# Will this change to a Trainium2 kernel pass its check?

The kernel runs 3 model parts in a row (beit, qwen317, starcoder3) on the 8 cores of one Trainium2 chip. It is written with Tile and Bass and kept as a source tree under src/, which a build step joins into one file. The check builds it, runs it in the instruction-level simulator with the race detector on, and compares the outputs with a reference. The source before the change passes.

## The change

~~~diff
--- a/src/beit/up.py
+++ b/src/beit/up.py
@@ -3,12 +3,12 @@
 from src.common import groups, stream, turn, unfold
 from src.common.core import ACTF
 from src.common.order import after
-def begin(k, n, g, w):
+def rows(k, n):
     if n >= 2:
         k.dve.wait_ge(k.s["mm"], UP_GROUP[n - 2] + 1)
-    (u, place), slot = PLACE[n], n % 2
-    at = place * 128
-    unfold.emit(k, k["fc"][:, slot], k[f"fr{u}"][:, :, at : at + 128], KT, f"x.g{u}", 16)
+    u, place = PLACE[n]
+    unfold.emit(k, k["fc"][:, n % 2], k[f"fr{u}"][:, :, place * 128 : place * 128 + 128], KT, f"x.g{u}", 16)
+def begin(k, n, g, w):
     groups.begin(k, g)
     out = groups.pair(k, g)[:, 0:HID]
     if n == 0:
@@ -25,11 +25,12 @@
     sem, _ = groups.free(g)
     after(k.act.activation(out=k["hid"][:, n % 2, :], in_=out, func=ACTF.Gelu_apprx_tanh), k.s["mm"], g + 1).then_inc(k.s[sem], 2)
 def emit(k, n, g, w):
+    rows(k, n)
     begin(k, n, g, w)
     half(k, n, g, 1)
 def turn_hidden(k, n, g, v):
     sem, value = groups.free(g)
     k.pe.wait_ge(k.s[sem], value + 2)
     turn.emit(k, v, k["hidT"][:, n % 2].rearrange("p b t -> p (b t)"), k["hid"][:, n % 2, :], KH)
-UP_GROUP = (0, 2, 4, 5, 18)
+UP_GROUP = (0, 1, 4, 6, 18)
 
--- a/src/qwen317/gate_up.py
+++ b/src/qwen317/gate_up.py
@@ -21,5 +21,5 @@
     sem, value = groups.free(g)
     k.pe.wait_ge(k.s[sem], value + 2)
     turn.emit(k, v, k["qhidT"][:, j, half * 3 : half * 3 + 3, :].rearrange("p b t -> p (b t)"), k["qhid"][:, half, :], 3)
-QKV_GROUP = (6, 9)
+QKV_GROUP = (5, 9)
 
--- a/src/timeline/beit.py
+++ b/src/timeline/beit.py
@@ -64,30 +64,30 @@
         if n == 3:
             mid.total(k, 1, 1)
     consts.table(k, ACTF.Gelu_apprx_tanh)
+    up.rows(k, 0)
+    up.begin(k, 0, 0, 0)
     mid.gather(k, 1, 1, 0)
+    up.half(k, 0, 0, 1)
 def beit_ffn(k):
-    up.emit(k, 0, 0, 0)
     mix.flip(k, 4)
     oproj.emit(k, 4)
+    up.emit(k, 1, 1, 1)
     up.turn_hidden(k, 0, 0, 10)
     mid.total(k, 2, 2)
-    down.emit(k, 0, 1, 10, 5)
-    up.emit(k, 1, 2, 1)
+    down.emit(k, 0, 2, 10, 5)
+    up.turn_hidden(k, 1, 1, 11)
     mid.mean(k, 2, 2)
-    up.turn_hidden(k, 1, 2, 11)
+    down.emit(k, 1, 3, 11, 6)
     mid.gather(k, 2, 2, 1)
-    down.emit(k, 1, 3, 11, 6)
     hand_over(k, 0, 3)
     q_in.mean(k, 0, 3)
     q_in.gather(k, 0, 3, 1)
     hand_over(k, 1, 4)
+    up.rows(k, 2)
     up.begin(k, 2, 4, 2)
     q_in.mean(k, 1, 4)
     up.half(k, 2, 4, 1)
     q_in.gather(k, 1, 4, 2)
-    up.emit(k, 3, 5, 3)
-    consts.table(k, ACTF.Exp)
-    up.turn_hidden(k, 2, 4, 12)
 def hand_over(k, j, u):
     out.total(k, j, u, True)
     q_in.stats(k, j, u)
--- a/src/timeline/qwen317.py
+++ b/src/timeline/qwen317.py
@@ -6,18 +6,21 @@
 from src.starcoder3 import ln_in as s_in
 from src.timeline.outputs import collected
 def qwen_attention(k):
-    q_qkv.matmul(k, 0, 6, 4)
-    q_qkv.rotate(k, 0, 6)
-    down.emit(k, 2, 7, 12, 7)
+    q_qkv.matmul(k, 0, 5, 3)
+    q_qkv.rotate(k, 0, 5)
+    up.emit(k, 3, 6, 4)
+    consts.table(k, ACTF.Exp)
     q_qkv.scale(k, 0)
-    up.turn_hidden(k, 3, 5, 13)
-    q_qkv.turn_rows(k, 0, 14)
-    q_scores.matmul(k, 0, 8, 14)
-    q_scores.exp(k, 0, 8)
+    up.turn_hidden(k, 2, 4, 12)
+    q_qkv.turn_rows(k, 0, 13)
+    q_scores.matmul(k, 0, 7, 13)
+    q_scores.exp(k, 0, 7)
+    down.emit(k, 2, 8, 12, 7)
+    up.turn_hidden(k, 3, 6, 14)
     out.collect(k, 0, 3)
     out.collect(k, 1, 4)
     q_qkv.matmul(k, 1, 9, 5)
-    q_mix.divide(k, 0, 8)
+    q_mix.divide(k, 0, 7)
     q_qkv.rotate(k, 1, 9)
     q_mix.emit(k, 0, 15, 10)
     q_qkv.scale(k, 1)
@@ -33,7 +36,7 @@
     q_oproj.emit(k, 1, 0, 14, 15, 10)
     q_oproj.emit(k, 1, 1, 14, 16, 11)
     mid.gather(k, 3, 5, 2)
-    down.emit(k, 3, 17, 13, 12)
+    down.emit(k, 3, 17, 14, 12)
     q_mid.total(k, 0, 6)
     q_mid.mean(k, 0, 6)
     q_mid.gather(k, 0, 6, 3)
~~~

## Review

The diff renumbers groups, w values and turn values over src/beit/up.py, src/qwen317/gate_up.py, src/timeline/beit.py and src/timeline/qwen317.py. The question is which files define and use groups.free, groups.begin, UP_GROUP, QKV_GROUP and the unfold helper over the whole of src.

~~~text
$ grep -rnE 'UP_GROUP|QKV_GROUP|def (free|begin|pair|emit|take|load)\(|unfold\.emit|\(GROUP|^[A-Z_]+ = \(' src
src/main.py:3:EIGHT = ("core_a", "core_b", "hbm")
src/starcoder3/down.py:3:def emit(k, j, h, g, v, q):
src/starcoder3/config.py:5:HALVES = (0, 1, 0)
src/starcoder3/plan.py:5:FAR = ("x.s3g0", "x.s3g1") + tuple("x.s3s" + n for n in THIRDS) + tuple("x.y2c" + n for n in THIRDS)
src/starcoder3/up.py:7:    unfold.emit(k, k[f"sc{j}"][:], k[f"sr{j}"][:], KT, f"x.s3g{j}", 16)
src/starcoder3/up.py:8:def emit(k, j, g, w, steps=range(KT)):
src/starcoder3/out.py:6:def emit(k, j, h, u):
src/qwen317/down.py:4:def emit(k, j, h, g, v, q, steps=range(KH)):
src/qwen317/mix.py:12:def emit(k, j, v, g):
src/qwen317/tables.py:3:def load(k, queue):
src/qwen317/tables.py:6:def emit(k):
src/qwen317/plan.py:12:SEMS = ("n.cs", "n.rot", "n.act", "n.dv", "n.pl", "n.ex", "n.pn")
src/qwen317/plan.py:13:FAR = ("x.q0", "x.q1", "x.qs0", "x.qs1", "x.qf0", "x.qf1", "x.y1")
src/qwen317/qkv.py:8:    unfold.emit(k, k[f"qc{j}"][:], k[f"qr{j}"][:], KT, f"x.q{j}", 16)
src/qwen317/gate_up.py:7:    k.dve.wait_ge(k.s["mm"], QKV_GROUP[j] + 1)
src/qwen317/gate_up.py:8:    unfold.emit(k, k[f"qc{j}"][:], k[f"qr{j}"][:], KT, f"x.qf{j}", 16)
src/qwen317/gate_up.py:9:def emit(k, j, half, g, w):
src/qwen317/gate_up.py:24:QKV_GROUP = (6, 9)
src/qwen317/oproj.py:4:def emit(k, j, h, gm, g, q):
src/schedule.py:47:SENDS = (5, 5)
src/common/turn.py:13:def emit(k, v, dst, src, blocks):
src/common/groups.py:3:def pair(k, g):
src/common/groups.py:5:def free(g):
src/common/groups.py:7:def begin(k, g):
src/common/order.py:2:RING = ("r0", "r1", "r2")
src/common/consts.py:4:SEMS = ("c.dve", "c.pool")
src/common/consts.py:10:def emit(k):
src/common/vectors.py:9:COLS = ("beit_g_a", "beit_b_a")
src/common/vectors.py:12:SEMS = ("c.ga", "c.vec", "c.vec2", "c.row", "c.row2", "c.gqk")
src/common/unfold.py:3:def emit(k, dst, every, blocks, recv, count):
src/beit/down.py:4:def emit(k, n, g, v, q):
src/beit/mix.py:10:def emit(k, n):
src/beit/config.py:6:ORDER = (3, 4, 0, 1, 2)
src/beit/config.py:7:UNITS = ((3, 1), (4, 1), (0, 2), (2, 1))
src/beit/config.py:8:PLACE = ((0, 0), (1, 0), (2, 0), (2, 1), (3, 0))
src/beit/plan.py:15:SEMS = ("c.x0", "c.x1", "c.x2", "c.x3", "c.x4", "c.xo", "c.pb", "l.dv", "l.pl", "l.act", "l.pe", "l.ev", "l.fold", "q.pe", "a.sc", "a.mx", "a.av", "a.dv", "a.t1", "a.me", "a.op", "o.pl")
src/beit/ln_in.py:7:def load(k, queue, tiles):
src/beit/up.py:6:def begin(k, n, g, w):
src/beit/up.py:8:        k.dve.wait_ge(k.s["mm"], UP_GROUP[n - 2] + 1)
src/beit/up.py:11:    unfold.emit(k, k["fc"][:, slot], k[f"fr{u}"][:, :, at : at + 128], KT, f"x.g{u}", 16)
(48 lines in all)
~~~

The grep named src/common/groups.py and src/common/unfold.py as the helpers, and QKV_GROUP's one user at src/qwen317/gate_up.py:7. The listing was cut at 40 of 48 lines. Question: what does unfold.emit wait on and copy with, since up.rows now runs it ahead of groups.begin?

~~~text
$ cat -n src/common/unfold.py | sed -n '1,40p'
1	from src.common.core import CORES
2	from src.common.order import after
3	def emit(k, dst, every, blocks, recv, count):
4	    src = every.rearrange("p r (k t) -> p k r t", k=blocks)
5	    i = k.dve.tensor_copy(out=dst.rearrange("p k (r t) -> p k r t", r=CORES), in_=src)
6	    after(i, k.s[recv], count).then_inc(k.s["uf"], 1)
~~~

The grep named src/common/groups.py:3-7 for pair, free and begin, which the renumbered groups go through. Question: which banks does group g use, and which semaphore and value does begin wait for?

~~~text
$ cat -n src/common/groups.py | sed -n '1,60p'
1	from src.common.order import RING
2	USED = 7
3	def pair(k, g):
4	    return k.ps[g % 3]
5	def free(g):
6	    return RING[g % 3], 2 * (USED + g // 3)
7	def begin(k, g):
8	    sem, value = free(g)
9	    k.pe.wait_ge(k.s[sem], value)
10	def tokens(k, outs, lhs, rhs, kt, first=True, before=None, steps=None):
11	    for i in steps or range(kt):
12	        if before:
13	            before(i)
14	        for n, out in enumerate(outs):
15	            last = k.pe.matmul(out, lhs(i), rhs(i, n), start=first and i == 0, stop=i == kt - 1)
16	    if i == kt - 1:
17	        last.then_inc(k.s["mm"], 1)
18	def add_row(k, out, row):
19	    k.pe.matmul(out, k["ones"][:, 0:128], row, start=True, stop=False)
~~~

unfold.py:3-6 showed a DVE tensor_copy that waits on recv and adds 1 to uf; groups.py showed bank g % 3, wait value 2 * (7 + g // 3), and mm rising once per token group. Question: what does src/beit/up.py wait on for uf and for w?

~~~text
$ cat -n src/beit/up.py | sed -n '1,40p'
1	from src.beit.config import HID, KH, KT, PLACE
2	from src.beit.plan import W_UP
3	from src.common import groups, stream, turn, unfold
4	from src.common.core import ACTF
5	from src.common.order import after
6	def begin(k, n, g, w):
7	    if n >= 2:
8	        k.dve.wait_ge(k.s["mm"], UP_GROUP[n - 2] + 1)
9	    (u, place), slot = PLACE[n], n % 2
10	    at = place * 128
11	    unfold.emit(k, k["fc"][:, slot], k[f"fr{u}"][:, :, at : at + 128], KT, f"x.g{u}", 16)
12	    groups.begin(k, g)
13	    out = groups.pair(k, g)[:, 0:HID]
14	    if n == 0:
15	        k.pe.wait_ge(k.s["c.row2"], 32)
16	    groups.add_row(k, out, k["row_beit_b_up"][:])
17	    k.pe.wait_ge(k.s["uf"], w + 1)
18	    half(k, n, g, 0)
19	def half(k, n, g, part):
20	    out, slot = groups.pair(k, g)[:, 0:HID], n % 2
21	    before = (lambda kt: [stream.need(k, W_UP[kt // 4 * 2 + c]) for c in range(2)]) if n == 0 else None
22	    groups.tokens(k, [out], lambda kt: k["fc"][:, slot, kt, :], lambda kt, _: k["b_wup"][:, kt, :], KT, False, before, range(part * 4, part * 4 + 4))
23	    if part == 0:
24	        return
25	    sem, _ = groups.free(g)
26	    after(k.act.activation(out=k["hid"][:, n % 2, :], in_=out, func=ACTF.Gelu_apprx_tanh), k.s["mm"], g + 1).then_inc(k.s[sem], 2)
27	def emit(k, n, g, w):
28	    begin(k, n, g, w)
29	    half(k, n, g, 1)
30	def turn_hidden(k, n, g, v):
31	    sem, value = groups.free(g)
32	    k.pe.wait_ge(k.s[sem], value + 2)
33	    turn.emit(k, v, k["hidT"][:, n % 2].rearrange("p b t -> p (b t)"), k["hid"][:, n % 2, :], KH)
34	UP_GROUP = (0, 2, 4, 5, 18)
~~~

unfold.py:6 adds 1 to uf on DVE for each unfold, and the diff adds up.rows(k, 2) directly ahead of up.begin(k, 2, 4, 2), moves up.emit for n = 3 behind qkv matmul 0 and swaps their w values 3 and 4. Question: who waits on uf, and where are the stream loads named?

~~~text
$ grep -rnE '"uf"|"fc"|"hid"|"hidT"|stream\.|"tn"|def turn|"mm"' src
src/starcoder3/down.py:5:        stream.need_tail(k, h, KH)
src/starcoder3/down.py:12:    parts.pack(k, ps, ("mm", g + 1), sem, q)
src/starcoder3/plan.py:15:    return stream.blocks(k["s_wup"], k.ins["starcoder3_w_up"].rearrange("(k p) n -> p k n", p=128), KT, 2, HID, HID)
src/starcoder3/plan.py:18:    return stream.blocks(k["s_wdn"][:, :, c], k.ins["starcoder3_w_down"].rearrange("(k p) n -> p k n", p=128)[:, :, c], KH, 1, 1024, 1024)
src/starcoder3/up.py:15:        k.pe.wait_ge(k.s["uf"], w + 1)
src/starcoder3/up.py:16:    before = (lambda kt: stream.need(k, W_UP[kt // 2])) if j == 0 else None
src/starcoder3/up.py:22:        after(k.act.activation(out=k["shid"][:, j, n, :], in_=out, func=ACTF.Gelu_apprx_tanh), k.s["mm"], g + 1).then_inc(k.s[sem], 1)
src/starcoder3/up.py:23:def turn_hidden(k, j, half, g, v):
src/qwen317/down.py:7:            stream.need(k, load)
src/qwen317/down.py:17:    parts.pack(k, ps, ("mm", g + 1), sem, q)
src/qwen317/mix.py:28:    i.then_inc(k.s["mm"], 1)
src/qwen317/mix.py:30:    after(k.dve.tensor_copy(out=k["qmixT"][:, j, :], in_=ps[:, 0:256]), k.s["mm"], g + 1).then_inc(k.s[sem], 2)
src/qwen317/plan.py:28:        out += stream.blocks(k["q_wqkv"][:, :, at : at + w], weight(k, name), KT, step, w)
src/qwen317/plan.py:29:    return out + stream.blocks(k["q_wo"], weight(k, "o"), HEADS, HEADS, D, 512)
src/qwen317/plan.py:31:    gate, up = (stream.blocks(k[dst], weight(k, name), KT, 2, HID, HID) for dst, name in (("q_wg", "gate"), ("q_wu", "up")))
src/qwen317/plan.py:35:        out += stream.blocks(k["q_wdn"][:, :, c], down[:, :, c], KH, 1, 1024, 1024)
src/qwen317/plan.py:36:    return stream.guarded(out, guards)
src/qwen317/scores.py:14:    i.then_inc(k.s["mm"], 1)
src/qwen317/scores.py:16:    after(k.dve.tensor_reduce(out=k["qnm"][:, j, :], in_=s, axis=AX.X, op=ALU.max, negate=True), k.s["mm"], g + 1).then_inc(k.s["n.ex"], 1)
src/qwen317/qkv.py:12:            stream.need(k, load)
src/qwen317/qkv.py:13:    k.pe.wait_ge(k.s["uf"], w + 1)
src/qwen317/qkv.py:20:    after(k.act.copy(out=raw, in_=ps[:, 0:512]), k.s["mm"], g + 1).then_inc(act, 1)
src/qwen317/qkv.py:41:def turn_rows(k, j, v):
src/qwen317/gate_up.py:7:    k.dve.wait_ge(k.s["mm"], QKV_GROUP[j] + 1)
src/qwen317/gate_up.py:11:    k.pe.wait_ge(k.s["uf"], w + 1)
src/qwen317/gate_up.py:12:    before = (lambda kt: [stream.need(k, W_GU[kt // 2 * 2 + n]) for n in range(2)]) if j == 0 and half == 0 else None
src/qwen317/gate_up.py:17:    after(k.act.activation(out=k["qsil"][:, half, :], in_=ps[:, 0:HALF], func=ACTF.Silu), k.s["mm"], g + 1).then_inc(k.s[sem], 1)
src/qwen317/gate_up.py:20:def turn_hidden(k, j, half, g, v):
src/qwen317/oproj.py:7:            stream.need(k, load)
src/qwen317/oproj.py:15:    parts.pack(k, ps, ("mm", g + 1), sem, q)
src/schedule.py:29:    first = stream.issue(k, first, beit.loads(k)[4:] + qwen.loads(k), 4)
src/schedule.py:31:    first = stream.issue(k, first, qwen.loads_ffn(k, {0: [("a.op", 5), ("x.q1", 16)], 16: [("mm", 20), ("x.qf1", 16)]}), 5)
src/schedule.py:32:    stream.issue(k, first, star.loads(k), 5)
src/schedule.py:33:    stream.tail(k, [star.loads_down(k, h) for h in range(3)], [("mm", 26), ("x.s3g1", 16)])
src/common/arena.py:28:def turn_bank(k, n):
src/common/groups.py:17:        last.then_inc(k.s["mm"], 1)
src/common/order.py:4:SHARED = RING + ("mm", "tp", "tb", "uf", "ow.pe", "ow.dv", "ow.pl") + tuple(f"ls{n}" for n in range(PARTS)) + ("hs0", "hs1")
src/common/unfold.py:6:    after(i, k.s[recv], count).then_inc(k.s["uf"], 1)
src/common/norms.py:6:TABLE = [("st6", (128, 3, 18), F32), ("mv", (128, 3, 2), F32), ("sq", (128, 3), F32), ("ms", (128, 6), F32), ("mm", (128, 6), F32), ("ve", (128, 3), F32),
src/common/norms.py:30:    ps, mm = arena.own_bank(k, STATS, STATS + 2 * n), k["mm"]
(61 lines in all)
~~~

The listing shows that up.py:17 waits for uf >= w + 1, and the grep shows that qkv.py:13 does likewise, so w is to be compared with the DVE unfold order. Hazards: uf order, ring r0-r2 reuse, turn count v, fc and hidT slot reuse, PE order. Question: what does the rest of src/timeline/qwen317.py call, with which w, g and v?

~~~text
$ cat -n src/timeline/qwen317.py | sed -n '1,66p'
1	from src.beit import down, mid, out, up
2	from src.common import consts
3	from src.common.core import ACTF
4	from src.qwen317 import down as q_down, gate_up, mid as q_mid, mix as q_mix, oproj as q_oproj, out as q_out
5	from src.qwen317 import qkv as q_qkv, scores as q_scores
6	from src.starcoder3 import ln_in as s_in
7	from src.timeline.outputs import collected
8	def qwen_attention(k):
9	    q_qkv.matmul(k, 0, 6, 4)
10	    q_qkv.rotate(k, 0, 6)
11	    down.emit(k, 2, 7, 12, 7)
12	    q_qkv.scale(k, 0)
13	    up.turn_hidden(k, 3, 5, 13)
14	    q_qkv.turn_rows(k, 0, 14)
15	    q_scores.matmul(k, 0, 8, 14)
16	    q_scores.exp(k, 0, 8)
17	    out.collect(k, 0, 3)
18	    out.collect(k, 1, 4)
19	    q_qkv.matmul(k, 1, 9, 5)
20	    q_mix.divide(k, 0, 8)
21	    q_qkv.rotate(k, 1, 9)
22	    q_mix.emit(k, 0, 15, 10)
23	    q_qkv.scale(k, 1)
24	    q_oproj.emit(k, 0, 0, 10, 11, 8)
25	    q_qkv.turn_rows(k, 1, 16)
26	    q_scores.matmul(k, 1, 12, 16)
27	    q_scores.exp(k, 1, 12)
28	    q_oproj.emit(k, 0, 1, 10, 13, 9)
29	    mid.total(k, 3, 5)
30	    q_mix.divide(k, 1, 12)
31	    q_mix.emit(k, 1, 17, 14)
32	    mid.mean(k, 3, 5)
33	    q_oproj.emit(k, 1, 0, 14, 15, 10)
34	    q_oproj.emit(k, 1, 1, 14, 16, 11)
35	    mid.gather(k, 3, 5, 2)
36	    down.emit(k, 3, 17, 13, 12)
37	    q_mid.total(k, 0, 6)
38	    q_mid.mean(k, 0, 6)
39	    q_mid.gather(k, 0, 6, 3)
40	    q_mid.total(k, 1, 7)
41	    up.begin(k, 4, 18, 6)
42	    q_mid.mean(k, 1, 7)
43	    up.half(k, 4, 18, 1)
44	    q_mid.gather(k, 1, 7, 3)
45	    up.turn_hidden(k, 4, 18, 18)
46	    gate_up.rows(k, 0)
47	    down.emit(k, 4, 19, 18, 13)
48	    consts.table(k, ACTF.Silu)
49	def qwen_ffn(k):
50	    gate_up.emit(k, 0, 0, 20, 7)
51	    gate_up.rows(k, 1)
52	    gate_up.emit(k, 0, 1, 21, 7)
53	    gate_up.turn_hidden(k, 0, 0, 20, 19)
54	    gate_up.emit(k, 1, 0, 22, 8)
55	    gate_up.turn_hidden(k, 0, 1, 21, 20)
56	    q_down.emit(k, 0, 0, 23, 20, 14)
57	    q_down.emit(k, 0, 1, 24, 20, 15)
58	    gate_up.turn_hidden(k, 1, 0, 22, 21)
59	    for n in (2, 3):
60	        out.total(k, n, n + 6, False)
61	        out.collect(k, n, n + 6)
62	    gate_up.emit(k, 1, 1, 25, 8)
63	    q_out.total(k, 0, 10)
64	    s_in.stats(k, 0, 10)
65	    gate_up.turn_hidden(k, 1, 1, 25, 22)
66	    s_in.mean(k, 0, 10)
~~~

The greps listed src/qwen317/qkv.py:8, 12, 13 and 20 as an unfold, a stream.need, a uf wait and an ACT copy after mm g + 1, for the matmul that the diff moves ahead of up.emit 3. Question: where is the unfold emitted, who frees the group's bank, and what do scale and turn_rows wait on?

~~~text
$ cat -n src/qwen317/qkv.py | sed -n '1,60p'
1	from src.common import groups, stream, turn, unfold
2	from src.common.core import ACTF, ALU
3	from src.common.order import after
4	from src.qwen317.config import DH, EPS, KT, SCALE
5	from src.qwen317.plan import W_QKV
6	DV = 7
7	def matmul(k, j, g, w):
8	    unfold.emit(k, k[f"qc{j}"][:], k[f"qr{j}"][:], KT, f"x.q{j}", 16)
9	    groups.begin(k, g)
10	    if j == 0:
11	        for load in W_QKV:
12	            stream.need(k, load)
13	    k.pe.wait_ge(k.s["uf"], w + 1)
14	    groups.tokens(k, [groups.pair(k, g)[:, 0:512]], lambda kt: k[f"qc{j}"][:, kt, :], lambda kt, _: k["q_wqkv"][:, kt, :], KT)
15	def rotate(k, j, g):
16	    v, p, dv, pl, act = k.dve, k.pool, k.s["n.dv"], k.s["n.pl"], k.s["n.act"]
17	    sem, value = groups.free(g)
18	    d0, a0, ps = DV * j, 3 * j, groups.pair(k, g)
19	    raw, qa, qb = k["qraw"][:, j, :], k["qa"][:, j, :], k["qb"][:, j, :]
20	    after(k.act.copy(out=raw, in_=ps[:, 0:512]), k.s["mm"], g + 1).then_inc(act, 1)
21	    for h in range(3):
22	        i = k.act.activation(out=k["qsq"][:, h, :], in_=ps[:, h * DH : h * DH + DH], func=ACTF.Square, accum_out=k["qss"][:, j, h : h + 1])
23	        (after(i, act, a0 + 1) if h == 0 else i).then_inc(*((k.s[sem], 2) if h == 2 else (act, 1)))
24	    if j == 0:
25	        v.wait_ge(k.s["n.rot"], 18)
26	    halves = lambda t: t.rearrange("p (h s d) -> p h s d", h=3, s=2)
27	    r2 = k["rot2"][:, j, :].rearrange("p (h s d) -> p h s d", h=3, s=2)
28	    after(v.tensor_tensor(out=qa, in0=raw[:, 0:384], in1=k["rot1"][:, j, :], op=ALU.mult), act, a0 + 1).then_inc(dv, 1)
29	    for s in range(2):
30	        v.tensor_tensor(out=halves(qb)[:, :, s, :], in0=halves(raw[:, 0:384])[:, :, 1 - s, :], in1=r2[:, :, s, :], op=ALU.mult).then_inc(dv, 1)
31	    i = v.tensor_scalar(out=k["qss"][:, j, 0:3], in0=k["qss"][:, j, 0:3], scalar1=1.0 / DH, scalar2=EPS, op0=ALU.mult, op1=ALU.add)
32	    after(i, k.s[sem], value + 2).then_inc(dv, 1)
33	    after(p.tensor_tensor(out=k["qrs"][:, j, 0:3], in0=k["qss"][:, j, 0:3], in1=k["mhalf"][:, 0:3], op=ALU.pow), dv, d0 + 4).then_inc(pl, 1)
34	    after(v.tensor_tensor(out=k["qrow"][:, j, :], in0=qa, in1=qb, op=ALU.add), dv, d0 + 3).then_inc(dv, 1)
35	def scale(k, j):
36	    v, dv, d0 = k.dve, k.s["n.dv"], DV * j
37	    v.wait_ge(k.s["n.pl"], j + 1)
38	    row = k["qrow"][:, j, 256:384]
39	    after(v.tensor_scalar(out=row, in0=row, scalar1=k["qrs"][:, j, 2:3], scalar2=None, op0=ALU.mult), dv, d0 + 5).then_inc(dv, 1)
40	    v.tensor_scalar(out=k["qsc"][:, j, :], in0=k["qrs"][:, j, 0:2], scalar1=SCALE, scalar2=None, op0=ALU.mult).then_inc(dv, 1)
41	def turn_rows(k, j, v):
42	    k.pe.wait_ge(k.s["n.dv"], DV * j + 6)
43	    turn.emit(k, v, k["qkT"][:, j].rearrange("p h t -> p (h t)"), k["qrow"][:, j, :], 3)
~~~

qwen317.py:41 calls up.begin(k, 4, 18, 6), which the diff leaves as is while it moves the unfold out of begin into rows; no hunk adds rows for 4. qkv.py:8 unfolds in matmul and frees its group from line 23. Question: which lines of src call up.begin, up.emit, rows or an unfold, so who raises uf?

~~~text
$ grep -rnE 'up\.begin|up\.emit|up\.rows|def rows|\.rows\(k|rows\(k|unfold\.emit|"uf"|fr3|fr\{' src
src/starcoder3/ln_in.py:8:    norms.ln_rows(k, u, [k["y1"][:, j, :]], HALVES, "starcoder3_g_m", "starcoder3_b_m")
src/starcoder3/up.py:6:def rows(k, j):
src/starcoder3/up.py:7:    unfold.emit(k, k[f"sc{j}"][:], k[f"sr{j}"][:], KT, f"x.s3g{j}", 16)
src/starcoder3/up.py:15:        k.pe.wait_ge(k.s["uf"], w + 1)
src/qwen317/ln_in.py:11:    norms.rms_rows(k, u, k["y0"][:, 3 + j, :], (0, 0), "qwen317_g_a")
src/qwen317/mid.py:14:    norms.rms_rows(k, u, k["qx2"][:, j, :], (0, 1), "qwen317_g_m")
src/qwen317/qkv.py:8:    unfold.emit(k, k[f"qc{j}"][:], k[f"qr{j}"][:], KT, f"x.q{j}", 16)
src/qwen317/qkv.py:13:    k.pe.wait_ge(k.s["uf"], w + 1)
src/qwen317/qkv.py:41:def turn_rows(k, j, v):
src/qwen317/gate_up.py:6:def rows(k, j):
src/qwen317/gate_up.py:8:    unfold.emit(k, k[f"qc{j}"][:], k[f"qr{j}"][:], KT, f"x.qf{j}", 16)
src/qwen317/gate_up.py:11:    k.pe.wait_ge(k.s["uf"], w + 1)
src/common/arena.py:32:def own_rows(k, a, b):
src/common/order.py:4:SHARED = RING + ("mm", "tp", "tb", "uf", "ow.pe", "ow.dv", "ow.pl") + tuple(f"ls{n}" for n in range(PARTS)) + ("hs0", "hs1")
src/common/vectors.py:38:def load_rows(k, queue, names, sem):
src/common/unfold.py:6:    after(i, k.s[recv], count).then_inc(k.s["uf"], 1)
src/common/norms.py:41:def ln_rows(k, u, rows, blocks, g, b):
src/common/norms.py:65:def rms_rows(k, u, x, blocks, g):
src/common/norms.py:75:        i = k.pe.transpose(arena.own_rows(k, h * 128, h * 128 + 128), k["rows"][:, h * 128 : h * 128 + 128], k["ident"][:])
src/common/norms.py:79:    after(k.dve.tensor_copy(out=k["hs"][:, u % 2, 0:w], in_=arena.own_rows(k, 0, w)), k.s["ow.pe"], 3 * u + 3).then_inc(k.s["ow.dv"], 1)
src/timeline/qwen317.py:14:    q_qkv.turn_rows(k, 0, 14)
src/timeline/qwen317.py:25:    q_qkv.turn_rows(k, 1, 16)
src/timeline/qwen317.py:41:    up.begin(k, 4, 18, 6)
src/timeline/qwen317.py:46:    gate_up.rows(k, 0)
src/timeline/qwen317.py:50:    gate_up.emit(k, 0, 0, 20, 7)
src/timeline/qwen317.py:51:    gate_up.rows(k, 1)
src/timeline/qwen317.py:52:    gate_up.emit(k, 0, 1, 21, 7)
src/timeline/qwen317.py:54:    gate_up.emit(k, 1, 0, 22, 8)
src/timeline/qwen317.py:62:    gate_up.emit(k, 1, 1, 25, 8)
src/timeline/beit.py:69:    up.emit(k, 0, 0, 0)
src/timeline/beit.py:75:    up.emit(k, 1, 2, 1)
src/timeline/beit.py:84:    up.begin(k, 2, 4, 2)
src/timeline/beit.py:88:    up.emit(k, 3, 5, 3)
src/timeline/starcoder3.py:5:    s_up.rows(k, 0)
src/timeline/starcoder3.py:6:    s_up.emit(k, 0, 28, 9, range(0, 6))
src/timeline/starcoder3.py:12:    s_up.emit(k, 0, 28, 9, range(6, 12))
src/timeline/starcoder3.py:14:    s_up.emit(k, 0, 28, 9, range(12, 18))
src/timeline/starcoder3.py:16:    s_up.emit(k, 0, 28, 9, range(18, 24))
src/timeline/starcoder3.py:17:    s_up.rows(k, 1)
src/timeline/starcoder3.py:18:    s_up.emit(k, 1, 29, 10)
(47 lines in all)
~~~

qwen317.py:45-46 put up.turn_hidden(k, 4, 18, 18) ahead of gate_up.rows(k, 0), and the up.py:30-33 lines end in turn.emit. Question: which engine copies the turned block out in src/common/turn.py, and which semaphore does it wait on before a later unfold could run?

~~~text
$ cat -n src/common/turn.py | sed -n '1,40p'
1	from src.common import arena
2	from src.common.order import after
3	def transposes(k, v, src, blocks):
4	    k.pe.wait_ge(k.s["tb"], v)
5	    out = arena.turn_bank(k, blocks * 128)
6	    for b in range(blocks):
7	        i = k.pe.transpose(out[:, b * 128 : b * 128 + 128], src[:, b * 128 : b * 128 + 128], k["ident"][:])
8	    i.then_inc(k.s["tp"], 1)
9	def copy_out(k, v, dst, blocks, act=False):
10	    out = arena.turn_bank(k, blocks * 128)
11	    i = k.act.copy(out=dst, in_=out) if act else k.dve.tensor_copy(out=dst, in_=out)
12	    after(i, k.s["tp"], v + 1).then_inc(k.s["tb"], 1)
13	def emit(k, v, dst, src, blocks):
14	    transposes(k, v, src, blocks)
15	    copy_out(k, v, dst, blocks)
~~~

gate_up.py:7-8 was listed as a DVE wait on QKV_GROUP[j] + 1 followed by an unfold on x.qf{j}, called at qwen317.py:46 and 51. Question: what does gate_up.emit wait on with w 7 and 8, and in what order do its PE and ACT steps stand?

~~~text
$ cat -n src/qwen317/gate_up.py | sed -n '1,24p'
1	from src.common import groups, stream, turn, unfold
2	from src.common.core import ACTF, ALU
3	from src.common.order import after
4	from src.qwen317.config import HALF, KT
5	from src.qwen317.plan import W_GU
6	def rows(k, j):
7	    k.dve.wait_ge(k.s["mm"], QKV_GROUP[j] + 1)
8	    unfold.emit(k, k[f"qc{j}"][:], k[f"qr{j}"][:], KT, f"x.qf{j}", 16)
9	def emit(k, j, half, g, w):
10	    groups.begin(k, g)
11	    k.pe.wait_ge(k.s["uf"], w + 1)
12	    before = (lambda kt: [stream.need(k, W_GU[kt // 2 * 2 + n]) for n in range(2)]) if j == 0 and half == 0 else None
13	    ps, c = groups.pair(k, g), slice(half * HALF, half * HALF + HALF)
14	    weights = (k["q_wg"], k["q_wu"])
15	    groups.tokens(k, [ps[:, 0:HALF], ps[:, 512 : 512 + HALF]], lambda kt: k[f"qc{j}"][:, kt, :], lambda kt, n: weights[n][:, kt, c], KT, True, before)
16	    sem, value = groups.free(g)
17	    after(k.act.activation(out=k["qsil"][:, half, :], in_=ps[:, 0:HALF], func=ACTF.Silu), k.s["mm"], g + 1).then_inc(k.s[sem], 1)
18	    i = k.dve.tensor_tensor(out=k["qhid"][:, half, :], in0=ps[:, 512 : 512 + HALF], in1=k["qsil"][:, half, :], op=ALU.mult)
19	    after(i, k.s[sem], value + 1).then_inc(k.s[sem], 1)
20	def turn_hidden(k, j, half, g, v):
21	    sem, value = groups.free(g)
22	    k.pe.wait_ge(k.s[sem], value + 2)
23	    turn.emit(k, v, k["qhidT"][:, j, half * 3 : half * 3 + 3, :].rearrange("p b t -> p (b t)"), k["qhid"][:, half, :], 3)
24	QKV_GROUP = (6, 9)
~~~

turn.py:11-12 shows the turn copy on DVE waiting tp >= v + 1, placed by qwen317.py:45 before gate_up.rows(k, 0) at line 46; the last grep was cut at 40 of 47 lines. Question: what is the complete list of lines that name uf or call unfold.emit or up.begin in src?

~~~text
$ grep -rnE '"uf"|unfold\.emit|up\.begin\(|beit\.up|import .*\bup\b' src
src/starcoder3/up.py:7:    unfold.emit(k, k[f"sc{j}"][:], k[f"sr{j}"][:], KT, f"x.s3g{j}", 16)
src/starcoder3/up.py:15:        k.pe.wait_ge(k.s["uf"], w + 1)
src/qwen317/qkv.py:8:    unfold.emit(k, k[f"qc{j}"][:], k[f"qr{j}"][:], KT, f"x.q{j}", 16)
src/qwen317/qkv.py:13:    k.pe.wait_ge(k.s["uf"], w + 1)
src/qwen317/gate_up.py:8:    unfold.emit(k, k[f"qc{j}"][:], k[f"qr{j}"][:], KT, f"x.qf{j}", 16)
src/qwen317/gate_up.py:11:    k.pe.wait_ge(k.s["uf"], w + 1)
src/common/order.py:4:SHARED = RING + ("mm", "tp", "tb", "uf", "ow.pe", "ow.dv", "ow.pl") + tuple(f"ls{n}" for n in range(PARTS)) + ("hs0", "hs1")
src/common/unfold.py:6:    after(i, k.s[recv], count).then_inc(k.s["uf"], 1)
src/timeline/qwen317.py:1:from src.beit import down, mid, out, up
src/timeline/qwen317.py:41:    up.begin(k, 4, 18, 6)
src/timeline/beit.py:1:from src.beit import down, ln_in, mid, mix, oproj, out, qkv, scores, up
src/timeline/beit.py:84:    up.begin(k, 2, 4, 2)
src/timeline/starcoder3.py:2:from src.starcoder3 import down as s_down, ln_in as s_in, out as s_out, up as s_up
src/beit/up.py:11:    unfold.emit(k, k["fc"][:, slot], k[f"fr{u}"][:, :, at : at + 128], KT, f"x.g{u}", 16)
src/beit/up.py:17:    k.pe.wait_ge(k.s["uf"], w + 1)
~~~

turn.py:4 and 12 tie the transposes and DVE copies to tb and tp by v, so order on PE and DVE matters in src/timeline/beit.py too. Question: do lines 60-95 contain another unfold that changes the uf count before group 18?

~~~text
$ cat -n src/timeline/beit.py | sed -n '40,96p'
40	        scores.soft(k, 0, head)
41	    for n in range(5):
42	        if n < 4:
43	            scores.matmul(k, n + 1, 0)
44	        if n:
45	            mix.flip(k, n - 1)
46	        if n < 4:
47	            scores.soft(k, n + 1, 0)
48	        if n == 3:
49	            mid.mean(k, 0, 0)
50	        mix.turn_head(k, n, 0)
51	        if n:
52	            oproj.emit(k, n - 1)
53	        if n == 4:
54	            mid.mean(k, 1, 1)
55	        mix.turn_head(k, n, 1)
56	        if n < 4:
57	            scores.matmul(k, n + 1, 1)
58	            scores.soft(k, n + 1, 1)
59	        if n == 2:
60	            mid.total(k, 0, 0)
61	        if n == 3:
62	            mid.gather(k, 0, 0, 0)
63	        mix.emit(k, n)
64	        if n == 3:
65	            mid.total(k, 1, 1)
66	    consts.table(k, ACTF.Gelu_apprx_tanh)
67	    mid.gather(k, 1, 1, 0)
68	def beit_ffn(k):
69	    up.emit(k, 0, 0, 0)
70	    mix.flip(k, 4)
71	    oproj.emit(k, 4)
72	    up.turn_hidden(k, 0, 0, 10)
73	    mid.total(k, 2, 2)
74	    down.emit(k, 0, 1, 10, 5)
75	    up.emit(k, 1, 2, 1)
76	    mid.mean(k, 2, 2)
77	    up.turn_hidden(k, 1, 2, 11)
78	    mid.gather(k, 2, 2, 1)
79	    down.emit(k, 1, 3, 11, 6)
80	    hand_over(k, 0, 3)
81	    q_in.mean(k, 0, 3)
82	    q_in.gather(k, 0, 3, 1)
83	    hand_over(k, 1, 4)
84	    up.begin(k, 2, 4, 2)
85	    q_in.mean(k, 1, 4)
86	    up.half(k, 2, 4, 1)
87	    q_in.gather(k, 1, 4, 2)
88	    up.emit(k, 3, 5, 3)
89	    consts.table(k, ACTF.Exp)
90	    up.turn_hidden(k, 2, 4, 12)
91	def hand_over(k, j, u):
92	    out.total(k, j, u, True)
93	    q_in.stats(k, j, u)
~~~

The last grep lists four unfold.emit calls and four PE waits on uf in full, and beit.py:68-90 adds no other unfold. Nothing in the diff gives up.begin(k, 4, 18, 6) at qwen317.py:41 its rows(k, 4). Question: does the check on the changed kernel report the wait cycle between PE and DVE?

## Verdict

1. The change moves the unfold out of up.begin into up.rows (diff of src/beit/up.py). Rows for 0 and 2 are called in beit.py; emit calls it for 1 and 3. qwen317.py:41, up.begin(k, 4, 18, 6), lies outside the hunks and gets no rows(k, 4).
2. Before, begin itself ran the unfold (up.py:11), raising uf (unfold.py:6) to 7 ahead of the PE wait uf >= w + 1 = 7 (up.py:17).
3. Now the unfolds ahead of line 41 are up 0, 1, 2, qkv 0 (qkv.py:8), up 3 and qkv 1: 6. PE stops at 7.
4. The next unfold is gate_up.rows(k, 0), qwen317.py:46. Ahead of it on DVE, line 45 places turn 18's copy, waiting tp >= 19 (turn.py:11-12). Its transposes stand on PE behind the stopped wait. PE waits for DVE and DVE for PE.
5. The w values of the moved matmuls agree with their unfold order: qkv 0 waits 4 and up 3 waits 5. Turns run 10, 11, 12, 13, 14 in order. The fc guards 0 + 1 and 1 + 1 name groups 0 and 1, which up 0 and up 1 now use.
6. Still open: the queue order of down 1 ahead of mid.gather(2, 2, 1), ring releases in scores.py and parts.pack, and the arena's banks. They weigh less than the missing unfold, which likely gives a deadlock.

Forecast: deadlock.

## The check

~~~text
tile_stack_beit_qwen317_starcoder3.py: 48 modules, 1341 lines
E   concourse.bass_interp.DeadlockException: Deadlock detected!
Core 6 deadlocked waiting for Sem134 (mm), sem=18 is_ge 20 in I-346
Core 6 deadlocked waiting for Sem134 (mm), sem=18 is_ge 19 in I-2801
Core 6 deadlocked waiting for Sem139 (ow_dv), sem=90 is_ge 93 in I-1648
Core 6 deadlocked waiting for Sem137 (uf), sem=6 is_ge 7 in I-1641
Core 6 deadlocked waiting for Sem138 (ow_pe), sem=22 is_ge 23 in I-2800
(cores stuck: [0, 1, 2, 3, 4, 5, 6, 7]; every core's waits and its program are in check.log)
1 failed
~~~

## Finding the cause

The run deadlocked with uf at 6 and a wait for 7 in I-1641, as the verdict counted, but the ow_pe wait at 22 of 23 in I-2800 was not named there. Question: what does check.log give for these waits?

~~~text
$ grep -rnE 'I-(1641|2800|2801|1648|346)\b' check.log
17: Core 6 deadlocked waiting for Sem134 (mm), sem=18 is_ge 20 in instruction I-346
18: Core 6 deadlocked waiting for Sem134 (mm), sem=18 is_ge 19 in instruction I-2801
19: Core 6 deadlocked waiting for Sem139 (ow_dv), sem=90 is_ge 93 in instruction I-1648
20: Core 6 deadlocked waiting for Sem137 (uf), sem=6 is_ge 7 in instruction I-1641
21: Core 6 deadlocked waiting for Sem138 (ow_pe), sem=22 is_ge 23 in instruction I-2800
320: Core 7 deadlocked waiting for Sem134 (mm), sem=18 is_ge 20 in instruction I-346
321: Core 7 deadlocked waiting for Sem134 (mm), sem=18 is_ge 19 in instruction I-2801
322: Core 7 deadlocked waiting for Sem139 (ow_dv), sem=90 is_ge 93 in instruction I-1648
323: Core 7 deadlocked waiting for Sem137 (uf), sem=6 is_ge 7 in instruction I-1641
324: Core 7 deadlocked waiting for Sem138 (ow_pe), sem=22 is_ge 23 in instruction I-2800
354: Core 3 deadlocked waiting for Sem134 (mm), sem=18 is_ge 20 in instruction I-346
355: Core 3 deadlocked waiting for Sem134 (mm), sem=18 is_ge 19 in instruction I-2801
356: Core 3 deadlocked waiting for Sem139 (ow_dv), sem=90 is_ge 93 in instruction I-1648
357: Core 3 deadlocked waiting for Sem137 (uf), sem=6 is_ge 7 in instruction I-1641
358: Core 3 deadlocked waiting for Sem138 (ow_pe), sem=22 is_ge 23 in instruction I-2800
415: Core 1 deadlocked waiting for Sem134 (mm), sem=18 is_ge 20 in instruction I-346
416: Core 1 deadlocked waiting for Sem134 (mm), sem=18 is_ge 19 in instruction I-2801
417: Core 1 deadlocked waiting for Sem139 (ow_dv), sem=90 is_ge 93 in instruction I-1648
418: Core 1 deadlocked waiting for Sem137 (uf), sem=6 is_ge 7 in instruction I-1641
419: Core 1 deadlocked waiting for Sem138 (ow_pe), sem=22 is_ge 23 in instruction I-2800
476: Core 0 deadlocked waiting for Sem134 (mm), sem=18 is_ge 20 in instruction I-346
477: Core 0 deadlocked waiting for Sem134 (mm), sem=18 is_ge 19 in instruction I-2801
478: Core 0 deadlocked waiting for Sem139 (ow_dv), sem=90 is_ge 93 in instruction I-1648
479: Core 0 deadlocked waiting for Sem137 (uf), sem=6 is_ge 7 in instruction I-1641
480: Core 0 deadlocked waiting for Sem138 (ow_pe), sem=22 is_ge 23 in instruction I-2800
537: Core 2 deadlocked waiting for Sem134 (mm), sem=18 is_ge 20 in instruction I-346
538: Core 2 deadlocked waiting for Sem134 (mm), sem=18 is_ge 19 in instruction I-2801
(80 lines in all)
~~~

The output puts ow_pe at 22 with a wait for 23, and norms.py:79 waits for ow.pe at 3 * u + 3, so the statistics path stands near. Question: which engine in src/common/norms.py waits for 3u + 2 with u = 7, and what on PE raises it?

~~~text
$ cat -n src/common/norms.py | sed -n '26,82p'
26	    v.tensor_copy(out=k["ms"][:, 0:n], in_=mean)
27	    after(v.tensor_tensor(out=k["ms"][:, n : 2 * n], in0=k["sq"][:, 0:n], in1=var, op=ALU.add), dv, d + 5).then_inc(dv, 1)
28	def ln_mean(k, u, n, eps):
29	    v, dv, d = k.dve, k.s["ow.dv"], STEPS * u
30	    ps, mm = arena.own_bank(k, STATS, STATS + 2 * n), k["mm"]
31	    k.pe.wait_ge(dv, d + 6)
32	    k.pe.matmul(ps, k["mean8"][:], k["ms"][:, 0 : 2 * n], start=True, stop=True).then_inc(k.s["ow.pe"], 1)
33	    after(v.tensor_copy(out=mm[:, 0 : 2 * n], in_=ps), k.s["ow.pe"], 3 * u + 2).then_inc(dv, 1)
34	    after(v.tensor_tensor(out=k["sq"][:, 0:n], in0=mm[:, 0:n], in1=mm[:, 0:n], op=ALU.mult), dv, d + 7).then_inc(dv, 1)
35	    i = v.scalar_tensor_tensor(out=k["ve"][:, 0:n], in0=mm[:, n : 2 * n], scalar=eps, in1=k["sq"][:, 0:n], op0=ALU.add, op1=ALU.subtract)
36	    after(i, dv, d + 8).then_inc(dv, 1)
37	    power(k, u, n)
38	def power(k, u, n):
39	    i = k.pool.tensor_tensor(out=k["rstd"][:, 0:n], in0=k["ve"][:, 0:n], in1=k["mhalf"][:, 0:n], op=ALU.pow)
40	    after(i, k.s["ow.dv"], STEPS * u + 9).then_inc(k.s["ow.pl"], 1)
41	def ln_rows(k, u, rows, blocks, g, b):
42	    v, dv, w = k.dve, k.s["ow.dv"], 128 * len(blocks)
43	    for r, x in enumerate(rows):
44	        for at, h in enumerate(blocks):
45	            c = slice(at * 128, at * 128 + 128)
46	            i = v.scalar_tensor_tensor(out=k["xa"][:, r * w + at * 128 : r * w + at * 128 + 128], in0=x[:, h * 128 : h * 128 + 128], scalar=k["mm"][:, r : r + 1],
47	                                       in1=gain(k, g)[:, c], op0=ALU.subtract, op1=ALU.mult)
48	    i.then_inc(dv, 1)
49	    v.wait_ge(k.s["ow.pl"], u + 1)
50	    for r in range(len(rows)):
51	        c = slice(r * w, r * w + w)
52	        i = v.scalar_tensor_tensor(out=k["rows"][:, c], in0=k["xa"][:, c], scalar=k["rstd"][:, r : r + 1], in1=gain(k, b), op0=ALU.mult, op1=ALU.add)
53	        after(i, dv, STEPS * u + 10)
54	    i.then_inc(dv, 1)
55	def rms_stats(k, u, x, w):
56	    i = k.dve.scalar_tensor_tensor(out=k["tmp"][:, 0:w], in0=x, scalar=1.0 / w, in1=x, op0=ALU.mult, op1=ALU.mult, accum_out=k["ms"][:, 0:1])
57	    after(i, k.s["ow.dv"], STEPS * u + 2).then_inc(k.s["ow.dv"], 4)
58	def rms_mean(k, u, eps):
59	    ps = arena.own_bank(k, STATS, STATS + 1)
60	    k.pe.wait_ge(k.s["ow.dv"], STEPS * u + 6)
61	    k.pe.matmul(ps, k["mean8"][:], k["ms"][:, 0:1], start=True, stop=True).then_inc(k.s["ow.pe"], 1)
62	    i = k.dve.tensor_scalar(out=k["ve"][:, 0:1], in0=ps, scalar1=eps, scalar2=None, op0=ALU.add)
63	    after(i, k.s["ow.pe"], 3 * u + 2).then_inc(k.s["ow.dv"], 3)
64	    power(k, u, 1)
65	def rms_rows(k, u, x, blocks, g):
66	    k.dve.wait_ge(k.s["ow.pl"], u + 1)
67	    for at, h in enumerate(blocks):
68	        c = slice(at * 128, at * 128 + 128)
69	        i = k.dve.scalar_tensor_tensor(out=k["rows"][:, c], in0=x[:, h * 128 : h * 128 + 128], scalar=k["rstd"][:, 0:1], in1=gain(k, g)[:, c], op0=ALU.mult, op1=ALU.mult)
70	    i.then_inc(k.s["ow.dv"], 2)
71	def flip(k, u, blocks, sends):
72	    w = blocks * 128
73	    k.pe.wait_ge(k.s["ow.dv"], STEPS * u + 11)
74	    for h in range(blocks):
75	        i = k.pe.transpose(arena.own_rows(k, h * 128, h * 128 + 128), k["rows"][:, h * 128 : h * 128 + 128], k["ident"][:])
76	    i.then_inc(k.s["ow.pe"], 1)
77	    if sends:
78	        k.dve.wait_ge(k.s[f"hs{u % 2}"], 16 * sends)
79	    after(k.dve.tensor_copy(out=k["hs"][:, u % 2, 0:w], in_=arena.own_rows(k, 0, w)), k.s["ow.pe"], 3 * u + 3).then_inc(k.s["ow.dv"], 1)
80	    return k["hs"][:, u % 2, 0:w]
~~~

The earlier diff gave up.rows to n = 0 and 2 and through emit to n = 1 and 3. Question: in the changed tree, which lines call up.rows or up.begin in the timelines, and is n = 4 at src/timeline/qwen317.py without rows?

~~~text
$ grep -rnE 'up\.(rows|begin|emit|half)\(' src/timeline
src/timeline/qwen317.py:11:    up.emit(k, 3, 6, 4)
src/timeline/qwen317.py:44:    up.begin(k, 4, 18, 6)
src/timeline/qwen317.py:46:    up.half(k, 4, 18, 1)
src/timeline/qwen317.py:49:    gate_up.rows(k, 0)
src/timeline/qwen317.py:53:    gate_up.emit(k, 0, 0, 20, 7)
src/timeline/qwen317.py:54:    gate_up.rows(k, 1)
src/timeline/qwen317.py:55:    gate_up.emit(k, 0, 1, 21, 7)
src/timeline/qwen317.py:57:    gate_up.emit(k, 1, 0, 22, 8)
src/timeline/qwen317.py:65:    gate_up.emit(k, 1, 1, 25, 8)
src/timeline/beit.py:67:    up.rows(k, 0)
src/timeline/beit.py:68:    up.begin(k, 0, 0, 0)
src/timeline/beit.py:70:    up.half(k, 0, 0, 1)
src/timeline/beit.py:74:    up.emit(k, 1, 1, 1)
src/timeline/beit.py:86:    up.rows(k, 2)
src/timeline/beit.py:87:    up.begin(k, 2, 4, 2)
src/timeline/beit.py:89:    up.half(k, 2, 4, 1)
src/timeline/starcoder3.py:5:    s_up.rows(k, 0)
src/timeline/starcoder3.py:6:    s_up.emit(k, 0, 28, 9, range(0, 6))
src/timeline/starcoder3.py:12:    s_up.emit(k, 0, 28, 9, range(6, 12))
src/timeline/starcoder3.py:14:    s_up.emit(k, 0, 28, 9, range(12, 18))
src/timeline/starcoder3.py:16:    s_up.emit(k, 0, 28, 9, range(18, 24))
src/timeline/starcoder3.py:17:    s_up.rows(k, 1)
src/timeline/starcoder3.py:18:    s_up.emit(k, 1, 29, 10)
~~~

check.log showed uf >= 7 and ow_pe >= 23 waits; norms.py:63 gives 3 * 7 + 2 for u = 7, and the grep confirmed no rows for n = 4. Question: does the check pass once rows(k, 4) stands ahead of up.begin(k, 4, 18, 6)?

Core 6 stops with PE at uf 6, waiting for 7 (I-1641), and DVE at ow_pe 22, waiting for 23 (I-2800). The change took the unfold out of up.begin and put it in up.rows, but left up.begin(k, 4, 18, 6), now src/timeline/qwen317.py:44, without rows(k, 4). Six unfolds precede it: up 0 to 3, qkv 0 and qkv 1. DVE runs on to the statistics of u = 7, 3 * 7 + 2 = 23 at norms.py:63, whose PE matmul (norms.py:61) stands behind the PE wait on uf. The seventh unfold, gate_up.rows(k, 0) at line 49, stands behind that DVE wait. The cycle closes; mm stays at 18, so ACT at 19 and SP at 20 wait as well.

~~~diff
--- a/src/timeline/qwen317.py
+++ b/src/timeline/qwen317.py
@@ -41,6 +41,7 @@
     q_mid.mean(k, 0, 6)
     q_mid.gather(k, 0, 6, 3)
     q_mid.total(k, 1, 7)
+    up.rows(k, 4)
     up.begin(k, 4, 18, 6)
     q_mid.mean(k, 1, 7)
     up.half(k, 4, 18, 1)
~~~

The unfold of n = 4 waits for mm >= UP_GROUP[2] + 1 = 5 and for x.g3, then raises uf to 7, so PE runs group 18 and u = 7 goes on. The deadlock should go away and the check likely passes; the send queue order and the arena's banks were not read.

~~~text
tile_stack_beit_qwen317_starcoder3.py: 48 modules, 1342 lines
Relative error of output 0 in the simulator: 3.385e-03
Relative error of output 1 in the simulator: 4.868e-03
Relative error of output 2 in the simulator: 5.447e-03
1 passed
~~~

## Why

The change moved the unfold from up.begin into up.rows in src/beit/up.py, but src/timeline/qwen317.py still called up.begin(k, 4, 18, 6) without rows(k, 4). Six unfolds raised uf, and PE waited for 7 (up.py:17). DVE waited for ow_pe 23 at u = 7 (norms.py:63), raised by a PE matmul (norms.py:61) that stood behind the PE wait on uf. The next unfold, gate_up.rows(k, 0), stood behind that DVE wait. All eight cores deadlocked; core 6 showed uf at 6 and ow_pe at 22, and adding up.rows(k, 4) alone made the check pass. In the source before the change and in the version that passed, the unfold for n = 4 stood on DVE ahead of the wait for ow_pe 23; without it, uf stayed at 6 and the run deadlocked.

Read before the verdict: src/common/unfold.py:1-40, src/common/groups.py:1-60, src/beit/up.py:1-40, src/timeline/qwen317.py:1-66, src/qwen317/qkv.py:1-60, src/common/turn.py:1-40, src/qwen317/gate_up.py:1-24, src/timeline/beit.py:40-96.
